# Will this change to a Trainium2 kernel pass its check?

The kernel runs 3 model parts in a row (beit, qwen317, starcoder3) on the 8 cores of one Trainium2 chip. It is written with Tile and Bass and kept as a source tree under src/, which a build step joins into one file. The check builds it, runs it in the instruction-level simulator with the race detector on, and compares the outputs with a reference. The source before the change passes.

## The change

~~~diff
--- a/src/beit/up.py
+++ b/src/beit/up.py
@@ -3,12 +3,12 @@
 from src.common import groups, stream, turn, unfold
 from src.common.core import ACTF
 from src.common.order import after
-def begin(k, n, g, w):
+def rows(k, n):
     if n >= 2:
         k.dve.wait_ge(k.s["mm"], UP_GROUP[n - 2] + 1)
-    (u, place), slot = PLACE[n], n % 2
-    at = place * 128
-    unfold.emit(k, k["fc"][:, slot], k[f"fr{u}"][:, :, at : at + 128], KT, f"x.g{u}", 16)
+    u, place = PLACE[n]
+    unfold.emit(k, k["fc"][:, n % 2], k[f"fr{u}"][:, :, place * 128 : place * 128 + 128], KT, f"x.g{u}", 16)
+def begin(k, n, g, w):
     groups.begin(k, g)
     out = groups.pair(k, g)[:, 0:HID]
     if n == 0:
@@ -25,11 +25,12 @@
     sem, _ = groups.free(g)
     after(k.act.activation(out=k["hid"][:, n % 2, :], in_=out, func=ACTF.Gelu_apprx_tanh), k.s["mm"], g + 1).then_inc(k.s[sem], 2)
 def emit(k, n, g, w):
+    rows(k, n)
     begin(k, n, g, w)
     half(k, n, g, 1)
 def turn_hidden(k, n, g, v):
     sem, value = groups.free(g)
     k.pe.wait_ge(k.s[sem], value + 2)
     turn.emit(k, v, k["hidT"][:, n % 2].rearrange("p b t -> p (b t)"), k["hid"][:, n % 2, :], KH)
-UP_GROUP = (0, 2, 4, 5, 18)
+UP_GROUP = (0, 1, 4, 6, 18)
 
--- a/src/qwen317/gate_up.py
+++ b/src/qwen317/gate_up.py
@@ -21,5 +21,5 @@
     sem, value = groups.free(g)
     k.pe.wait_ge(k.s[sem], value + 2)
     turn.emit(k, v, k["qhidT"][:, j, half * 3 : half * 3 + 3, :].rearrange("p b t -> p (b t)"), k["qhid"][:, half, :], 3)
-QKV_GROUP = (6, 9)
+QKV_GROUP = (5, 9)
 
--- a/src/timeline/beit.py
+++ b/src/timeline/beit.py
@@ -64,30 +64,30 @@
         if n == 3:
             mid.total(k, 1, 1)
     consts.table(k, ACTF.Gelu_apprx_tanh)
+    up.rows(k, 0)
+    up.begin(k, 0, 0, 0)
     mid.gather(k, 1, 1, 0)
+    up.half(k, 0, 0, 1)
 def beit_ffn(k):
-    up.emit(k, 0, 0, 0)
     mix.flip(k, 4)
     oproj.emit(k, 4)
+    up.emit(k, 1, 1, 1)
     up.turn_hidden(k, 0, 0, 10)
     mid.total(k, 2, 2)
-    down.emit(k, 0, 1, 10, 5)
-    up.emit(k, 1, 2, 1)
+    down.emit(k, 0, 2, 10, 5)
+    up.turn_hidden(k, 1, 1, 11)
     mid.mean(k, 2, 2)
-    up.turn_hidden(k, 1, 2, 11)
+    down.emit(k, 1, 3, 11, 6)
     mid.gather(k, 2, 2, 1)
-    down.emit(k, 1, 3, 11, 6)
     hand_over(k, 0, 3)
     q_in.mean(k, 0, 3)
     q_in.gather(k, 0, 3, 1)
     hand_over(k, 1, 4)
+    up.rows(k, 2)
     up.begin(k, 2, 4, 2)
     q_in.mean(k, 1, 4)
     up.half(k, 2, 4, 1)
     q_in.gather(k, 1, 4, 2)
-    up.emit(k, 3, 5, 3)
-    consts.table(k, ACTF.Exp)
-    up.turn_hidden(k, 2, 4, 12)
 def hand_over(k, j, u):
     out.total(k, j, u, True)
     q_in.stats(k, j, u)
--- a/src/timeline/qwen317.py
+++ b/src/timeline/qwen317.py
@@ -6,18 +6,21 @@
 from src.starcoder3 import ln_in as s_in
 from src.timeline.outputs import collected
 def qwen_attention(k):
-    q_qkv.matmul(k, 0, 6, 4)
-    q_qkv.rotate(k, 0, 6)
-    down.emit(k, 2, 7, 12, 7)
+    q_qkv.matmul(k, 0, 5, 3)
+    q_qkv.rotate(k, 0, 5)
+    up.emit(k, 3, 6, 4)
+    consts.table(k, ACTF.Exp)
     q_qkv.scale(k, 0)
-    up.turn_hidden(k, 3, 5, 13)
-    q_qkv.turn_rows(k, 0, 14)
-    q_scores.matmul(k, 0, 8, 14)
-    q_scores.exp(k, 0, 8)
+    up.turn_hidden(k, 2, 4, 12)
+    q_qkv.turn_rows(k, 0, 13)
+    q_scores.matmul(k, 0, 7, 13)
+    q_scores.exp(k, 0, 7)
+    down.emit(k, 2, 8, 12, 7)
+    up.turn_hidden(k, 3, 6, 14)
     out.collect(k, 0, 3)
     out.collect(k, 1, 4)
     q_qkv.matmul(k, 1, 9, 5)
-    q_mix.divide(k, 0, 8)
+    q_mix.divide(k, 0, 7)
     q_qkv.rotate(k, 1, 9)
     q_mix.emit(k, 0, 15, 10)
     q_qkv.scale(k, 1)
@@ -33,7 +36,7 @@
     q_oproj.emit(k, 1, 0, 14, 15, 10)
     q_oproj.emit(k, 1, 1, 14, 16, 11)
     mid.gather(k, 3, 5, 2)
-    down.emit(k, 3, 17, 13, 12)
+    down.emit(k, 3, 17, 14, 12)
     q_mid.total(k, 0, 6)
     q_mid.mean(k, 0, 6)
     q_mid.gather(k, 0, 6, 3)
~~~

## Review

The diff splits a new up.rows off up.begin, swaps group numbers and renumbers turn slots. What does the unchanged src/beit/up.py contain, in particular UP_GROUP, begin, half and turn_hidden with their waits?

~~~text
$ cat -n src/beit/up.py | sed -n '1,60p'
1	from src.beit.config import HID, KH, KT, PLACE
2	from src.beit.plan import W_UP
3	from src.common import groups, stream, turn, unfold
4	from src.common.core import ACTF
5	from src.common.order import after
6	def begin(k, n, g, w):
7	    if n >= 2:
8	        k.dve.wait_ge(k.s["mm"], UP_GROUP[n - 2] + 1)
9	    (u, place), slot = PLACE[n], n % 2
10	    at = place * 128
11	    unfold.emit(k, k["fc"][:, slot], k[f"fr{u}"][:, :, at : at + 128], KT, f"x.g{u}", 16)
12	    groups.begin(k, g)
13	    out = groups.pair(k, g)[:, 0:HID]
14	    if n == 0:
15	        k.pe.wait_ge(k.s["c.row2"], 32)
16	    groups.add_row(k, out, k["row_beit_b_up"][:])
17	    k.pe.wait_ge(k.s["uf"], w + 1)
18	    half(k, n, g, 0)
19	def half(k, n, g, part):
20	    out, slot = groups.pair(k, g)[:, 0:HID], n % 2
21	    before = (lambda kt: [stream.need(k, W_UP[kt // 4 * 2 + c]) for c in range(2)]) if n == 0 else None
22	    groups.tokens(k, [out], lambda kt: k["fc"][:, slot, kt, :], lambda kt, _: k["b_wup"][:, kt, :], KT, False, before, range(part * 4, part * 4 + 4))
23	    if part == 0:
24	        return
25	    sem, _ = groups.free(g)
26	    after(k.act.activation(out=k["hid"][:, n % 2, :], in_=out, func=ACTF.Gelu_apprx_tanh), k.s["mm"], g + 1).then_inc(k.s[sem], 2)
27	def emit(k, n, g, w):
28	    begin(k, n, g, w)
29	    half(k, n, g, 1)
30	def turn_hidden(k, n, g, v):
31	    sem, value = groups.free(g)
32	    k.pe.wait_ge(k.s[sem], value + 2)
33	    turn.emit(k, v, k["hidT"][:, n % 2].rearrange("p b t -> p (b t)"), k["hid"][:, n % 2, :], KH)
34	UP_GROUP = (0, 2, 4, 5, 18)
~~~

src/beit/up.py shows UP_GROUP as the DVE guard on the fc slot, w as an absolute count of "uf", and hid written by n % 2. How does src/common/groups.py choose the bank pair, the free semaphore and its value for a group number?

~~~text
$ cat -n src/common/groups.py | sed -n '1,19p'
1	from src.common.order import RING
2	USED = 7
3	def pair(k, g):
4	    return k.ps[g % 3]
5	def free(g):
6	    return RING[g % 3], 2 * (USED + g // 3)
7	def begin(k, g):
8	    sem, value = free(g)
9	    k.pe.wait_ge(k.s[sem], value)
10	def tokens(k, outs, lhs, rhs, kt, first=True, before=None, steps=None):
11	    for i in steps or range(kt):
12	        if before:
13	            before(i)
14	        for n, out in enumerate(outs):
15	            last = k.pe.matmul(out, lhs(i), rhs(i, n), start=first and i == 0, stop=i == kt - 1)
16	    if i == kt - 1:
17	        last.then_inc(k.s["mm"], 1)
18	def add_row(k, out, row):
19	    k.pe.matmul(out, k["ones"][:, 0:128], row, start=True, stop=False)
~~~

groups.py sends group g to k.ps[g % 3] with a free threshold of 2 * (7 + g // 3), and "mm" rises once as a group ends, so group numbers must follow PE order. How does Qwen's timeline proceed around groups 5 to 18?

~~~text
$ cat -n src/timeline/qwen317.py | sed -n '1,71p'
1	from src.beit import down, mid, out, up
2	from src.common import consts
3	from src.common.core import ACTF
4	from src.qwen317 import down as q_down, gate_up, mid as q_mid, mix as q_mix, oproj as q_oproj, out as q_out
5	from src.qwen317 import qkv as q_qkv, scores as q_scores
6	from src.starcoder3 import ln_in as s_in
7	from src.timeline.outputs import collected
8	def qwen_attention(k):
9	    q_qkv.matmul(k, 0, 6, 4)
10	    q_qkv.rotate(k, 0, 6)
11	    down.emit(k, 2, 7, 12, 7)
12	    q_qkv.scale(k, 0)
13	    up.turn_hidden(k, 3, 5, 13)
14	    q_qkv.turn_rows(k, 0, 14)
15	    q_scores.matmul(k, 0, 8, 14)
16	    q_scores.exp(k, 0, 8)
17	    out.collect(k, 0, 3)
18	    out.collect(k, 1, 4)
19	    q_qkv.matmul(k, 1, 9, 5)
20	    q_mix.divide(k, 0, 8)
21	    q_qkv.rotate(k, 1, 9)
22	    q_mix.emit(k, 0, 15, 10)
23	    q_qkv.scale(k, 1)
24	    q_oproj.emit(k, 0, 0, 10, 11, 8)
25	    q_qkv.turn_rows(k, 1, 16)
26	    q_scores.matmul(k, 1, 12, 16)
27	    q_scores.exp(k, 1, 12)
28	    q_oproj.emit(k, 0, 1, 10, 13, 9)
29	    mid.total(k, 3, 5)
30	    q_mix.divide(k, 1, 12)
31	    q_mix.emit(k, 1, 17, 14)
32	    mid.mean(k, 3, 5)
33	    q_oproj.emit(k, 1, 0, 14, 15, 10)
34	    q_oproj.emit(k, 1, 1, 14, 16, 11)
35	    mid.gather(k, 3, 5, 2)
36	    down.emit(k, 3, 17, 13, 12)
37	    q_mid.total(k, 0, 6)
38	    q_mid.mean(k, 0, 6)
39	    q_mid.gather(k, 0, 6, 3)
40	    q_mid.total(k, 1, 7)
41	    up.begin(k, 4, 18, 6)
42	    q_mid.mean(k, 1, 7)
43	    up.half(k, 4, 18, 1)
44	    q_mid.gather(k, 1, 7, 3)
45	    up.turn_hidden(k, 4, 18, 18)
46	    gate_up.rows(k, 0)
47	    down.emit(k, 4, 19, 18, 13)
48	    consts.table(k, ACTF.Silu)
49	def qwen_ffn(k):
50	    gate_up.emit(k, 0, 0, 20, 7)
51	    gate_up.rows(k, 1)
52	    gate_up.emit(k, 0, 1, 21, 7)
53	    gate_up.turn_hidden(k, 0, 0, 20, 19)
54	    gate_up.emit(k, 1, 0, 22, 8)
55	    gate_up.turn_hidden(k, 0, 1, 21, 20)
56	    q_down.emit(k, 0, 0, 23, 20, 14)
57	    q_down.emit(k, 0, 1, 24, 20, 15)
58	    gate_up.turn_hidden(k, 1, 0, 22, 21)
59	    for n in (2, 3):
60	        out.total(k, n, n + 6, False)
61	        out.collect(k, n, n + 6)
62	    gate_up.emit(k, 1, 1, 25, 8)
63	    q_out.total(k, 0, 10)
64	    s_in.stats(k, 0, 10)
65	    gate_up.turn_hidden(k, 1, 1, 25, 22)
66	    s_in.mean(k, 0, 10)
67	    q_down.emit(k, 1, 0, 26, 22, 16, range(0, 3))
68	    collected(k, "y0", "x.y0", 5)
69	    s_in.gather(k, 0, 10, 4)
70	    q_down.emit(k, 1, 0, 26, 22, 16, range(3, 6))
71	    q_down.emit(k, 1, 1, 27, 22, 17)
~~~

The new PE order numbers groups 0 to 9 as up 0, up 1, down 0, down 1, up 2, qkv 0, up 3, scores 0, down 2, qkv 1, with turns 10 to 15 in sequence. Who else uses "uf", the unfold module and k["fc"]?

~~~text
$ grep -rnE '"uf"|unfold\.|"fc"|"qfc"|QKV_GROUP|UP_GROUP|PLACE\b' src
src/starcoder3/up.py:7:    unfold.emit(k, k[f"sc{j}"][:], k[f"sr{j}"][:], KT, f"x.s3g{j}", 16)
src/starcoder3/up.py:15:        k.pe.wait_ge(k.s["uf"], w + 1)
src/qwen317/qkv.py:8:    unfold.emit(k, k[f"qc{j}"][:], k[f"qr{j}"][:], KT, f"x.q{j}", 16)
src/qwen317/qkv.py:13:    k.pe.wait_ge(k.s["uf"], w + 1)
src/qwen317/gate_up.py:7:    k.dve.wait_ge(k.s["mm"], QKV_GROUP[j] + 1)
src/qwen317/gate_up.py:8:    unfold.emit(k, k[f"qc{j}"][:], k[f"qr{j}"][:], KT, f"x.qf{j}", 16)
src/qwen317/gate_up.py:11:    k.pe.wait_ge(k.s["uf"], w + 1)
src/qwen317/gate_up.py:24:QKV_GROUP = (6, 9)
src/common/order.py:4:SHARED = RING + ("mm", "tp", "tb", "uf", "ow.pe", "ow.dv", "ow.pl") + tuple(f"ls{n}" for n in range(PARTS)) + ("hs0", "hs1")
src/common/unfold.py:6:    after(i, k.s[recv], count).then_inc(k.s["uf"], 1)
src/beit/down.py:1:from src.beit.config import KH, PLACE
src/beit/down.py:14:    u, at = PLACE[n][0], PLACE[n][1] * 128
src/beit/config.py:8:PLACE = ((0, 0), (1, 0), (2, 0), (2, 1), (3, 0))
src/beit/plan.py:14:FFN = [("fc", (128, 2, KT, 128), BF), ("hid", (128, 2, HID), BF), ("hidT", (128, 2, KH, 128), BF)]
src/beit/up.py:1:from src.beit.config import HID, KH, KT, PLACE
src/beit/up.py:8:        k.dve.wait_ge(k.s["mm"], UP_GROUP[n - 2] + 1)
src/beit/up.py:9:    (u, place), slot = PLACE[n], n % 2
src/beit/up.py:11:    unfold.emit(k, k["fc"][:, slot], k[f"fr{u}"][:, :, at : at + 128], KT, f"x.g{u}", 16)
src/beit/up.py:17:    k.pe.wait_ge(k.s["uf"], w + 1)
src/beit/up.py:22:    groups.tokens(k, [out], lambda kt: k["fc"][:, slot, kt, :], lambda kt, _: k["b_wup"][:, kt, :], KT, False, before, range(part * 4, part * 4 + 4))
src/beit/up.py:34:UP_GROUP = (0, 2, 4, 5, 18)
src/beit/oproj.py:1:from src.beit.config import PLACE
src/beit/oproj.py:13:    u, at = PLACE[n][0], PLACE[n][1] * 128
~~~

The unfold step is what up.rows now issues. What does src/common/unfold.py wait on, which engine does it run on, and what does it increment?

~~~text
$ cat -n src/common/unfold.py | sed -n '1,6p'
1	from src.common.core import CORES
2	from src.common.order import after
3	def emit(k, dst, every, blocks, recv, count):
4	    src = every.rearrange("p r (k t) -> p k r t", k=blocks)
5	    i = k.dve.tensor_copy(out=dst.rearrange("p k (r t) -> p k r t", r=CORES), in_=src)
6	    after(i, k.s[recv], count).then_inc(k.s["uf"], 1)
~~~

Turn slots 13 and 14 trade places between qkv 0 and up 3. Which waits and increments in src/common/turn.py guard the bank of a slot number v?

~~~text
$ cat -n src/common/turn.py | sed -n '1,15p'
1	from src.common import arena
2	from src.common.order import after
3	def transposes(k, v, src, blocks):
4	    k.pe.wait_ge(k.s["tb"], v)
5	    out = arena.turn_bank(k, blocks * 128)
6	    for b in range(blocks):
7	        i = k.pe.transpose(out[:, b * 128 : b * 128 + 128], src[:, b * 128 : b * 128 + 128], k["ident"][:])
8	    i.then_inc(k.s["tp"], 1)
9	def copy_out(k, v, dst, blocks, act=False):
10	    out = arena.turn_bank(k, blocks * 128)
11	    i = k.act.copy(out=dst, in_=out) if act else k.dve.tensor_copy(out=dst, in_=out)
12	    after(i, k.s["tp"], v + 1).then_inc(k.s["tb"], 1)
13	def emit(k, v, dst, src, blocks):
14	    transposes(k, v, src, blocks)
15	    copy_out(k, v, dst, blocks)
~~~

down 0 and down 2 take the new group numbers 2 and 8, down 1 keeps group 3, and all three keep their last arguments 5, 6 and 7. What do the arguments of src/beit/down.py mean, and which waits does it hold on hidT and its groups?

~~~text
$ cat -n src/beit/down.py | sed -n '1,15p'
1	from src.beit.config import KH, PLACE
2	from src.beit.plan import W_DN
3	from src.common import groups, parts, stream
4	def emit(k, n, g, v, q):
5	    if n == 0:
6	        for load in W_DN:
7	            stream.need(k, load)
8	    groups.begin(k, g)
9	    k.pe.wait_ge(k.s["tb"], v + 1)
10	    ps = groups.pair(k, g)
11	    groups.tokens(k, [ps[:, 0:512], ps[:, 512:1024]], lambda kt: k["hidT"][:, n % 2, kt, :], lambda kt, h: k["b_wdn"][:, kt, h * 512 : h * 512 + 512], KH)
12	    sem, value = groups.free(g)
13	    parts.pack(k, ps, ("mm", g + 1), sem, q)
14	    u, at = PLACE[n][0], PLACE[n][1] * 128
15	    parts.send(k, (sem, value + 2), q, k[f"bs{u}"][:, :, at : at + 128], f"x.s{u}")
~~~

The reads gave "uf" rising on DVE once per unfold, turns counted by "tb" and "tp", and down waiting on "tb" v + 1. Hazards now open: slots of fc, ring counts, engine blocking. mid.gather 1 now falls between up.begin and up.half of unit 0, and mid.gather 2 falls behind down 1. Which engines does src/beit/mid.py use, and which semaphores do total, mean and gather touch?

~~~text
$ cat -n src/beit/mid.py | sed -n '1,41p'
1	from src.beit.config import EPS, UNITS
2	from src.common import exchange, norms
3	from src.common.core import ALU
4	from src.common.norms import STEPS
5	from src.common.order import after
6	from src.common.vectors import BEIT, gain
7	def prepare(k):
8	    g = k.pool
9	    g.wait_ge(k.s["c.vec"], 16 * BEIT)
10	    g.tensor_tensor(out=k["bl"][:], in0=gain(k, "beit_b_o"), in1=gain(k, "beit_ls_a"), op=ALU.mult).then_inc(k.s["o.pl"], 1)
11	    g.tensor_tensor(out=k["bm"][:], in0=gain(k, "beit_b_down"), in1=gain(k, "beit_ls_m"), op=ALU.mult).then_inc(k.s["o.pl"], 1)
12	    g.wait_ge(k.s["c.xo"], 128)
13	    g.wait_ge(k.s["o.pl"], 2)
14	    g.tensor_tensor(out=k["xb"][:], in0=k["xo"][:], in1=wide(k["bl"], 5), op=ALU.add).then_inc(k.s["o.pl"], 1)
15	def wide(t, tiles):
16	    return t[:].unsqueeze(1).to_broadcast([128, tiles, 128])
17	def tiles_of(k, name, n):
18	    first, tiles = UNITS[n]
19	    return k[name][:, first : first + tiles, :]
20	def total(k, n, u):
21	    v, dv, x2, tiles = k.dve, k.s["ow.dv"], tiles_of(k, "xb", n), UNITS[n][1]
22	    w = 128 * tiles
23	    norms.total(k, u, k[f"bs{n}"], w, f"x.s{n}", tiles)
24	    if n == 0:
25	        v.wait_ge(k.s["o.pl"], 3)
26	    tmp, ps = (t.rearrange("p (i j) -> p i j", i=tiles) for t in (k["tmp"][:, 0:w], k.ps[3][:, 512 : 512 + w]))
27	    ls = gain(k, "beit_ls_a").unsqueeze(1).to_broadcast([128, tiles, 128])
28	    after(v.tensor_tensor(out=tmp, in0=ps, in1=ls, op=ALU.mult), k.s["ow.pe"], 3 * u + 1).then_inc(dv, 1)
29	    after(v.tensor_tensor(out=x2, in0=tmp, in1=x2, op=ALU.add), dv, STEPS * u + 1).then_inc(dv, 1)
30	    norms.ln_stats(k, u, rows(x2), (0,))
31	def rows(x):
32	    return [x[:, i, :] for i in range(x.shape[1])]
33	def mean(k, n, u):
34	    norms.ln_mean(k, u, UNITS[n][1], EPS)
35	    norms.ln_rows(k, u, rows(tiles_of(k, "xb", n)), (0,), "beit_g_m", "beit_b_m")
36	def gather(k, n, u, sends):
37	    hs = norms.flip(k, u, UNITS[n][1], sends)
38	    k.pool.wait_ge(k.s["ow.dv"], STEPS * (u + 1))
39	    exchange.gather(k, k[f"fr{n}"][:], hs, f"x.g{n}", f"hs{u % 2}")
40	    xb = tiles_of(k, "xb", n)
41	    k.pool.tensor_tensor(out=xb, in0=xb, in1=wide(k["bm"], UNITS[n][1]), op=ALU.add).then_inc(k.s["o.pl"], 1)
~~~

The mid.gather of units 1 and 2 changes its place, and src/common/norms.py holds flip, total, ln_mean and ln_rows. Which engines and waits do these steps use?

~~~text
$ cat -n src/common/norms.py | sed -n '1,80p'
1	from src.common import arena
2	from src.common.core import ALU, BF, CORES, F32
3	from src.common.order import after
4	from src.common.vectors import gain
5	STEPS = 12
6	TABLE = [("st6", (128, 3, 18), F32), ("mv", (128, 3, 2), F32), ("sq", (128, 3), F32), ("ms", (128, 6), F32), ("mm", (128, 6), F32), ("ve", (128, 3), F32),
7	         ("rstd", (128, 3), F32), ("xa", (128, 384), F32), ("rows", (128, 384), BF), ("tmp", (128, 384), F32), ("hs", (128, 2, 384), BF)]
8	STATS = 384
9	def total(k, u, slots, w, recv, pieces, steps=1):
10	    k.pe.wait_ge(k.s["ow.dv"], STEPS * u)
11	    k.pe.wait_ge(k.s[recv], 16 * pieces)
12	    for r in range(CORES):
13	        i = k.pe.matmul(arena.own_bank(k, 0, w), k["ident"][:], slots[:, r, :], start=r == 0, stop=r == CORES - 1)
14	    i.then_inc(k.s["ow.pe"], steps)
15	def ln_stats(k, u, rows, blocks):
16	    v, dv, d, n = k.dve, k.s["ow.dv"], STEPS * u, len(rows)
17	    for r, x in enumerate(rows):
18	        for at, h in enumerate(blocks):
19	            i = after(v.bn_stats(out=k["st6"][:, r, at * 6 : at * 6 + 6], in_=x[:, h * 128 : h * 128 + 128]), dv, d + 2)
20	    i.then_inc(dv, 1)
21	    for r in range(n):
22	        i = after(v.bn_aggr(out=k["mv"][:, r, :], in_=k["st6"][:, r, 0 : 6 * len(blocks)]), dv, d + 3)
23	    i.then_inc(dv, 1)
24	    mean, var = k["mv"][:, 0:n, 0], k["mv"][:, 0:n, 1]
25	    after(v.tensor_tensor(out=k["sq"][:, 0:n], in0=mean, in1=mean, op=ALU.mult), dv, d + 4).then_inc(dv, 1)
26	    v.tensor_copy(out=k["ms"][:, 0:n], in_=mean)
27	    after(v.tensor_tensor(out=k["ms"][:, n : 2 * n], in0=k["sq"][:, 0:n], in1=var, op=ALU.add), dv, d + 5).then_inc(dv, 1)
28	def ln_mean(k, u, n, eps):
29	    v, dv, d = k.dve, k.s["ow.dv"], STEPS * u
30	    ps, mm = arena.own_bank(k, STATS, STATS + 2 * n), k["mm"]
31	    k.pe.wait_ge(dv, d + 6)
32	    k.pe.matmul(ps, k["mean8"][:], k["ms"][:, 0 : 2 * n], start=True, stop=True).then_inc(k.s["ow.pe"], 1)
33	    after(v.tensor_copy(out=mm[:, 0 : 2 * n], in_=ps), k.s["ow.pe"], 3 * u + 2).then_inc(dv, 1)
34	    after(v.tensor_tensor(out=k["sq"][:, 0:n], in0=mm[:, 0:n], in1=mm[:, 0:n], op=ALU.mult), dv, d + 7).then_inc(dv, 1)
35	    i = v.scalar_tensor_tensor(out=k["ve"][:, 0:n], in0=mm[:, n : 2 * n], scalar=eps, in1=k["sq"][:, 0:n], op0=ALU.add, op1=ALU.subtract)
36	    after(i, dv, d + 8).then_inc(dv, 1)
37	    power(k, u, n)
38	def power(k, u, n):
39	    i = k.pool.tensor_tensor(out=k["rstd"][:, 0:n], in0=k["ve"][:, 0:n], in1=k["mhalf"][:, 0:n], op=ALU.pow)
40	    after(i, k.s["ow.dv"], STEPS * u + 9).then_inc(k.s["ow.pl"], 1)
41	def ln_rows(k, u, rows, blocks, g, b):
42	    v, dv, w = k.dve, k.s["ow.dv"], 128 * len(blocks)
43	    for r, x in enumerate(rows):
44	        for at, h in enumerate(blocks):
45	            c = slice(at * 128, at * 128 + 128)
46	            i = v.scalar_tensor_tensor(out=k["xa"][:, r * w + at * 128 : r * w + at * 128 + 128], in0=x[:, h * 128 : h * 128 + 128], scalar=k["mm"][:, r : r + 1],
47	                                       in1=gain(k, g)[:, c], op0=ALU.subtract, op1=ALU.mult)
48	    i.then_inc(dv, 1)
49	    v.wait_ge(k.s["ow.pl"], u + 1)
50	    for r in range(len(rows)):
51	        c = slice(r * w, r * w + w)
52	        i = v.scalar_tensor_tensor(out=k["rows"][:, c], in0=k["xa"][:, c], scalar=k["rstd"][:, r : r + 1], in1=gain(k, b), op0=ALU.mult, op1=ALU.add)
53	        after(i, dv, STEPS * u + 10)
54	    i.then_inc(dv, 1)
55	def rms_stats(k, u, x, w):
56	    i = k.dve.scalar_tensor_tensor(out=k["tmp"][:, 0:w], in0=x, scalar=1.0 / w, in1=x, op0=ALU.mult, op1=ALU.mult, accum_out=k["ms"][:, 0:1])
57	    after(i, k.s["ow.dv"], STEPS * u + 2).then_inc(k.s["ow.dv"], 4)
58	def rms_mean(k, u, eps):
59	    ps = arena.own_bank(k, STATS, STATS + 1)
60	    k.pe.wait_ge(k.s["ow.dv"], STEPS * u + 6)
61	    k.pe.matmul(ps, k["mean8"][:], k["ms"][:, 0:1], start=True, stop=True).then_inc(k.s["ow.pe"], 1)
62	    i = k.dve.tensor_scalar(out=k["ve"][:, 0:1], in0=ps, scalar1=eps, scalar2=None, op0=ALU.add)
63	    after(i, k.s["ow.pe"], 3 * u + 2).then_inc(k.s["ow.dv"], 3)
64	    power(k, u, 1)
65	def rms_rows(k, u, x, blocks, g):
66	    k.dve.wait_ge(k.s["ow.pl"], u + 1)
67	    for at, h in enumerate(blocks):
68	        c = slice(at * 128, at * 128 + 128)
69	        i = k.dve.scalar_tensor_tensor(out=k["rows"][:, c], in0=x[:, h * 128 : h * 128 + 128], scalar=k["rstd"][:, 0:1], in1=gain(k, g)[:, c], op0=ALU.mult, op1=ALU.mult)
70	    i.then_inc(k.s["ow.dv"], 2)
71	def flip(k, u, blocks, sends):
72	    w = blocks * 128
73	    k.pe.wait_ge(k.s["ow.dv"], STEPS * u + 11)
74	    for h in range(blocks):
75	        i = k.pe.transpose(arena.own_rows(k, h * 128, h * 128 + 128), k["rows"][:, h * 128 : h * 128 + 128], k["ident"][:])
76	    i.then_inc(k.s["ow.pe"], 1)
77	    if sends:
78	        k.dve.wait_ge(k.s[f"hs{u % 2}"], 16 * sends)
79	    after(k.dve.tensor_copy(out=k["hs"][:, u % 2, 0:w], in_=arena.own_rows(k, 0, w)), k.s["ow.pe"], 3 * u + 3).then_inc(k.s["ow.dv"], 1)
80	    return k["hs"][:, u % 2, 0:w]
~~~

A new hazard: begin loses its unfold, and the diff adds no up.rows ahead of up.begin(k, 4, 18, 6), which needs "uf" 7. Which calls of rows, begin, emit or matmul could supply that seventh increment?

~~~text
$ grep -rnE '\b(up|gate_up)\.(rows|begin|emit)\(|q_qkv\.matmul\(|def rows|def begin|rows\(k, (j|n)\)' src
src/starcoder3/up.py:6:def rows(k, j):
src/qwen317/gate_up.py:6:def rows(k, j):
src/common/groups.py:7:def begin(k, g):
src/timeline/qwen317.py:9:    q_qkv.matmul(k, 0, 6, 4)
src/timeline/qwen317.py:19:    q_qkv.matmul(k, 1, 9, 5)
src/timeline/qwen317.py:41:    up.begin(k, 4, 18, 6)
src/timeline/qwen317.py:46:    gate_up.rows(k, 0)
src/timeline/qwen317.py:50:    gate_up.emit(k, 0, 0, 20, 7)
src/timeline/qwen317.py:51:    gate_up.rows(k, 1)
src/timeline/qwen317.py:52:    gate_up.emit(k, 0, 1, 21, 7)
src/timeline/qwen317.py:54:    gate_up.emit(k, 1, 0, 22, 8)
src/timeline/qwen317.py:62:    gate_up.emit(k, 1, 1, 25, 8)
src/timeline/beit.py:69:    up.emit(k, 0, 0, 0)
src/timeline/beit.py:75:    up.emit(k, 1, 2, 1)
src/timeline/beit.py:84:    up.begin(k, 2, 4, 2)
src/timeline/beit.py:88:    up.emit(k, 3, 5, 3)
src/beit/mid.py:31:def rows(x):
src/beit/up.py:6:def begin(k, n, g, w):
~~~

After up.begin of unit 4 the old timeline calls q_mid.mean(k, 1, 7) at line 42, ahead of gate_up.rows at line 46. Does src/qwen317/mid.py make DVE wait in mean for a PE matmul that stands behind up.begin?

~~~text
$ cat -n src/qwen317/mid.py | sed -n '1,18p'
1	from src.common import exchange, norms
2	from src.common.core import ALU
3	from src.common.norms import STEPS
4	from src.common.order import after
5	from src.qwen317.config import EPS
6	def total(k, j, u):
7	    norms.total(k, u, k[f"qs{j}"], 256, f"x.qs{j}", 2)
8	    y0 = k["y0"][:, 3 + j, :].unsqueeze(1).to_broadcast([128, 2, 128])
9	    i = k.dve.tensor_tensor(out=k["qx2"][:, j, :].rearrange("p (h j) -> p h j", h=2), in0=k.ps[3][:, 512:768].rearrange("p (h j) -> p h j", h=2), in1=y0, op=ALU.add)
10	    after(i, k.s["ow.pe"], 3 * u + 1).then_inc(k.s["ow.dv"], 2)
11	    norms.rms_stats(k, u, k["qx2"][:, j, :], 256)
12	def mean(k, j, u):
13	    norms.rms_mean(k, u, EPS)
14	    norms.rms_rows(k, u, k["qx2"][:, j, :], (0, 1), "qwen317_g_m")
15	def gather(k, j, u, sends):
16	    rows = norms.flip(k, u, 2, sends)
17	    k.pool.wait_ge(k.s["ow.dv"], STEPS * (u + 1))
18	    exchange.gather(k, k[f"qr{j}"][:], rows, f"x.qf{j}", f"hs{u % 2}")
~~~

The grep and the diff give six unfolds ahead of up.begin(k, 4, 18, 6), where up.py line 17 waits for "uf" 7, and mid.py lines 12 to 14 with norms.py lines 61 to 63 put a DVE wait on a later PE matmul. Does the run of the changed kernel stop there?

## Verdict

1. The change takes the unfold out of up.begin into up.rows, called from up.emit and explicitly for units 0 and 2. It also reorders groups 1 to 8.
2. Closed: fc slots wait for "mm" 1 and 2 in the new UP_GROUP (groups 0 and 1), and qc0 for "mm" 6. Turns 12, 13, 14 follow PE order; down 3 uses turn 14.
3. The risk that weighs most: timeline/qwen317.py line 41, up.begin(k, 4, 18, 6), is outside both hunks. Before, begin itself unfolded unit 4 (up.py line 11), the seventh "uf" increment. Now no up.rows(k, 4) replaces it.
4. The earlier unfolds are up 0, 1, 2, qkv 0, up 3, qkv 1: six. PE waits for w + 1 = 7 (up.py line 17).
5. The next unfold is gate_up.rows(k, 0), line 46, on DVE. Ahead of it on DVE stands q_mid.mean(k, 1, 7), line 42: norms.py lines 62 and 63 wait on "ow.pe" for the matmul of line 61, behind PE's blocked wait. PE waits for DVE and DVE for PE.
6. Open: whether the detector objects to the new ring-semaphore neighbours. The cycle outweighs it.

Forecast: deadlock.

## The check

~~~text
tile_stack_beit_qwen317_starcoder3.py: 48 modules, 1341 lines
E   concourse.bass_interp.DeadlockException: Deadlock detected!
Core 7 deadlocked waiting for Sem134 (mm), sem=18 is_ge 20 in I-346
Core 7 deadlocked waiting for Sem134 (mm), sem=18 is_ge 19 in I-2801
Core 7 deadlocked waiting for Sem139 (ow_dv), sem=90 is_ge 93 in I-1648
Core 7 deadlocked waiting for Sem137 (uf), sem=6 is_ge 7 in I-1641
Core 7 deadlocked waiting for Sem138 (ow_pe), sem=22 is_ge 23 in I-2800
(cores stuck: [0, 1, 2, 3, 4, 5, 6, 7]; every core's waits and its program are in check.log)
1 failed
~~~

## Finding the cause

The run stops on all 8 cores, and core 7 shows "uf" at 6 against 7 and "ow_pe" at 22 against 23. In the changed src/timeline/qwen317.py, which lines stand around up.begin of unit 4, and is an up.rows call of that unit among them?

~~~text
$ cat -n src/timeline/qwen317.py | sed -n '8,54p'
8	def qwen_attention(k):
9	    q_qkv.matmul(k, 0, 5, 3)
10	    q_qkv.rotate(k, 0, 5)
11	    up.emit(k, 3, 6, 4)
12	    consts.table(k, ACTF.Exp)
13	    q_qkv.scale(k, 0)
14	    up.turn_hidden(k, 2, 4, 12)
15	    q_qkv.turn_rows(k, 0, 13)
16	    q_scores.matmul(k, 0, 7, 13)
17	    q_scores.exp(k, 0, 7)
18	    down.emit(k, 2, 8, 12, 7)
19	    up.turn_hidden(k, 3, 6, 14)
20	    out.collect(k, 0, 3)
21	    out.collect(k, 1, 4)
22	    q_qkv.matmul(k, 1, 9, 5)
23	    q_mix.divide(k, 0, 7)
24	    q_qkv.rotate(k, 1, 9)
25	    q_mix.emit(k, 0, 15, 10)
26	    q_qkv.scale(k, 1)
27	    q_oproj.emit(k, 0, 0, 10, 11, 8)
28	    q_qkv.turn_rows(k, 1, 16)
29	    q_scores.matmul(k, 1, 12, 16)
30	    q_scores.exp(k, 1, 12)
31	    q_oproj.emit(k, 0, 1, 10, 13, 9)
32	    mid.total(k, 3, 5)
33	    q_mix.divide(k, 1, 12)
34	    q_mix.emit(k, 1, 17, 14)
35	    mid.mean(k, 3, 5)
36	    q_oproj.emit(k, 1, 0, 14, 15, 10)
37	    q_oproj.emit(k, 1, 1, 14, 16, 11)
38	    mid.gather(k, 3, 5, 2)
39	    down.emit(k, 3, 17, 14, 12)
40	    q_mid.total(k, 0, 6)
41	    q_mid.mean(k, 0, 6)
42	    q_mid.gather(k, 0, 6, 3)
43	    q_mid.total(k, 1, 7)
44	    up.begin(k, 4, 18, 6)
45	    q_mid.mean(k, 1, 7)
46	    up.half(k, 4, 18, 1)
47	    q_mid.gather(k, 1, 7, 3)
48	    up.turn_hidden(k, 4, 18, 18)
49	    gate_up.rows(k, 0)
50	    down.emit(k, 4, 19, 18, 13)
51	    consts.table(k, ACTF.Silu)
52	def qwen_ffn(k):
53	    gate_up.emit(k, 0, 0, 20, 7)
54	    gate_up.rows(k, 1)
~~~

The patch will likely restore the unfold of unit 4, whose guard depends on UP_GROUP. Does the changed src/beit/up.py hold rows, begin and UP_GROUP as the diff shows them?

~~~text
$ cat -n src/beit/up.py | sed -n '1,36p'
1	from src.beit.config import HID, KH, KT, PLACE
2	from src.beit.plan import W_UP
3	from src.common import groups, stream, turn, unfold
4	from src.common.core import ACTF
5	from src.common.order import after
6	def rows(k, n):
7	    if n >= 2:
8	        k.dve.wait_ge(k.s["mm"], UP_GROUP[n - 2] + 1)
9	    u, place = PLACE[n]
10	    unfold.emit(k, k["fc"][:, n % 2], k[f"fr{u}"][:, :, place * 128 : place * 128 + 128], KT, f"x.g{u}", 16)
11	def begin(k, n, g, w):
12	    groups.begin(k, g)
13	    out = groups.pair(k, g)[:, 0:HID]
14	    if n == 0:
15	        k.pe.wait_ge(k.s["c.row2"], 32)
16	    groups.add_row(k, out, k["row_beit_b_up"][:])
17	    k.pe.wait_ge(k.s["uf"], w + 1)
18	    half(k, n, g, 0)
19	def half(k, n, g, part):
20	    out, slot = groups.pair(k, g)[:, 0:HID], n % 2
21	    before = (lambda kt: [stream.need(k, W_UP[kt // 4 * 2 + c]) for c in range(2)]) if n == 0 else None
22	    groups.tokens(k, [out], lambda kt: k["fc"][:, slot, kt, :], lambda kt, _: k["b_wup"][:, kt, :], KT, False, before, range(part * 4, part * 4 + 4))
23	    if part == 0:
24	        return
25	    sem, _ = groups.free(g)
26	    after(k.act.activation(out=k["hid"][:, n % 2, :], in_=out, func=ACTF.Gelu_apprx_tanh), k.s["mm"], g + 1).then_inc(k.s[sem], 2)
27	def emit(k, n, g, w):
28	    rows(k, n)
29	    begin(k, n, g, w)
30	    half(k, n, g, 1)
31	def turn_hidden(k, n, g, v):
32	    sem, value = groups.free(g)
33	    k.pe.wait_ge(k.s[sem], value + 2)
34	    turn.emit(k, v, k["hidT"][:, n % 2].rearrange("p b t -> p (b t)"), k["hid"][:, n % 2, :], KH)
35	UP_GROUP = (0, 1, 4, 6, 18)
~~~

No up.rows call of unit 4 stands in lines 8 to 54, and up.py lines 6 to 10 hold rows with the group 4 guard for it, UP_GROUP[2] + 1 = 5. Does the kernel pass once the unfold stands again between q_mid.total and up.begin?

The message names "uf" at 6 against 7 and "ow_pe" at 22 against 23. The change moved the unfold out of up.begin into up.rows (up.py lines 6 to 10), but left up.begin(k, 4, 18, 6) at line 44 of timeline/qwen317.py without up.rows(k, 4). Six unfolds run before it: up 0, 1, 2, qkv 0, up 3, qkv 1. PE waits for 6 + 1 = 7 at up.py line 17. The next unfold on DVE, gate_up.rows(k, 0) at line 49, stands behind q_mid.mean(k, 1, 7) at line 45, whose DVE step waits for "ow_pe" 3 * 7 + 2 = 23, raised by a PE matmul behind the blocked PE wait. The "mm" waits for 19 and 20 are for the ends of groups 18 and 19, which PE's blocked wait holds back.

~~~diff
--- a/src/timeline/qwen317.py
+++ b/src/timeline/qwen317.py
@@ -41,6 +41,7 @@
     q_mid.mean(k, 0, 6)
     q_mid.gather(k, 0, 6, 3)
     q_mid.total(k, 1, 7)
+    up.rows(k, 4)
     up.begin(k, 4, 18, 6)
     q_mid.mean(k, 1, 7)
     up.half(k, 4, 18, 1)
~~~

The kernel likely passes: the unfold of unit 4 raises "uf" to 7 before q_mid.mean reaches DVE, group 18 runs, and gate_up.rows(k, 0) then supplies the 8 that gate_up.emit needs with count 7. A race on the renumbered ring semaphores is the remaining doubt.

~~~text
tile_stack_beit_qwen317_starcoder3.py: 48 modules, 1342 lines
Relative error of output 0 in the simulator: 3.385e-03
Relative error of output 1 in the simulator: 4.868e-03
Relative error of output 2 in the simulator: 5.447e-03
1 passed
~~~

## Why

The change takes the unfold out of up.begin in src/beit/up.py and puts it in up.rows, but src/timeline/qwen317.py keeps up.begin(k, 4, 18, 6) without up.rows(k, 4). PE therefore waits for "uf" 7 after six unfolds. The next unfold, gate_up.rows(k, 0), stands on DVE behind q_mid.mean(k, 1, 7), whose DVE step waits for "ow.pe" 23 from a matmul behind PE's wait. The failed run shows "uf" at 6 against 7 and "ow_pe" at 22 against 23 on core 7; adding up.rows(k, 4) alone made the check pass.

The kernel stopped when unit 4's unfold was missing, and passed when it stood on DVE ahead of q_mid.mean(k, 1, 7), inside up.begin before the change and in up.rows after the repair.

Read before the verdict: src/beit/up.py:1-60, src/common/groups.py:1-19, src/timeline/qwen317.py:1-71, src/common/unfold.py:1-6, src/common/turn.py:1-15, src/beit/down.py:1-15, src/beit/mid.py:1-41, src/common/norms.py:1-80, src/qwen317/mid.py:1-18.
